# Will this change to a Trainium2 kernel pass its check?

The kernel runs 3 model parts in a row (pythia, gemma, granited) on the 8 cores of one Trainium2 chip. It is written with Tile and Bass and kept as a source tree under src/, which a build step joins into one file. The check builds it, runs it in the instruction-level simulator with the race detector on, and compares the outputs with a reference. The source before the change passes.

## The change

~~~diff
--- a/src/gemma/down.py
+++ b/src/gemma/down.py
@@ -6,38 +6,50 @@
 from src.gemma.config import COLS, D, NG, NT
 from src.gemma.consts import row_gain
 from src.gemma.oproj import my_share, scale, share
-from src.gemma.plan import allocate_down
+from src.gemma.plan import allocate_down, allocate_sums
 NEXT = 32
 STEP = 6
 ORDER = [(r, g, j) for some in (range(3), (3,)) for g in range(NG) for r in some for j in range(3)]
 def partial(k, t, half):
     return [(k.hid[t, g][:, r, j, :], k.w_down[9 * r + 3 * g + j][half]) for r, g, j in ORDER]
+def accumulated(k, t, half):
+    ps = k.bank("down", [P, COLS])
+    yield from accumulating(k.nc, ps[:], partial(k, t, half), range(STEP - 1, len(ORDER) - 1, STEP))
+    return ps
 def product(k, t):
     nc, send, z = k.nc, k.z_send[t % 2], k.zg[t % 2]
-    steps = range(STEP - 1, len(ORDER), STEP)
-    ps = k.bank("down", [P, COLS])
-    yield from accumulating(nc, ps[:], partial(k, t, 0), steps)
+    ps = yield from accumulated(k, t, 0)
     nc.scalar.copy(send[:], ps[:])
-    k.ex_out.to_mate(lambda rank: k.z_recv[t][:], lambda rank: send[:], k.z_recv[t])
-    ps = k.bank("down", [P, COLS])
-    yield from accumulating(nc, ps[:], partial(k, t, 1), steps)
+    k.ex_z.to_mate(lambda rank: k.z_recv[t][:], lambda rank: send[:], k.z_recv[t])
+    yield
+    ps = yield from accumulated(k, t, 1)
     nc.vector.tensor_tensor(out=z[:], in0=ps[:], in1=k.z_recv[t][:], op=ALU.add)
     my_share(k, t, "z", z[:])
     times(nc, z[:], z[:], k.g_m2[:])
+    yield
 def finish(k, t):
     add_scaled(k.nc, k.out_mine[t][:], k.zg[t % 2][:], scale(k, t, "z"), k.x1[:, t, :])
-    rows, mine, n = k.out_rows[t], k.out_mine[t], 0 if t else NEXT
-    if n:
-        k.ex_out.all_gather(row_halves(lambda rank, part: rows[part, rank, :], mine[0:n]), rows[0:n], n // 2)
-    k.ex_out.root(rows[n:P], mine[n:P], lambda rank: rows[n:P, rank, :])
+    if t:
+        to_root(k, t, 0)
+        return
+    rows, mine = k.out_rows[0], k.out_mine[0][0:NEXT]
+    k.ex_rows.all_gather(row_halves(lambda rank, part: rows[part, rank, :], mine), rows[0:NEXT], NEXT // 2)
+def to_root(k, t, n):
+    rows = k.out_rows[t][n:P]
+    k.ex_rows.root(rows, k.out_mine[t][n:P], lambda rank: rows[:, rank, :])
+def send_rest(k):
+    to_root(k, 0, NEXT)
 def store_tile(k, t):
-    store(k, k.nc.sync, slice(P * t, P * t + P), slice(0, D), k.out_rows[t][:].rearrange("p r c -> p (r c)"))
+    store(k, k.nc.scalar, slice(P * t, P * t + P), slice(0, D), k.out_rows[t][:].rearrange("p r c -> p (r c)"))
 def next_rows(k):
     return k.out_rows[0][0:NEXT].rearrange("p r c -> p (r c)")[:, 0:2048]
+def open_sums(k):
+    allocate_sums(k)
+    row_gain(k, k.g_m2, 1)
+    k.ex_z = open_block(k, "gemma_z", [k.rows["z"], *k.z_recv], 2 * NT, 4)
 def begin(k):
-    k.map.free("xs")
-    k.g_m2 = row_gain(k, k.map.tile("xs", "g_m2", [P, COLS], F32), 1)
     allocate_down(k)
-    k.ex_out = open_block(k, "gemma_out", [k.rows["z"], *k.z_recv, *k.out_rows], 3 * NT + 1, 6)
     return [product(k, t) for t in range(NT)]
+def open_rows(k):
+    k.ex_rows = open_block(k, "gemma_rows", k.out_rows, NT + 1, 3)
 
--- a/src/gemma/oproj.py
+++ b/src/gemma/oproj.py
@@ -13,7 +13,7 @@
     nc.tensor.matmul(ps[:], k.tok[t]["mine"][:, i : i + 1], k.consts.ident32[:], start=True, stop=True)
     row = k.row[n][32 * t : 32 * t + 1, :]
     nc.scalar.copy(row, ps[:])
-    block = k.ex_out if n == "z" else k.ex_mix
+    block = k.ex_z if n == "z" else k.ex_mix
     block.everyone(k.rows[n][32 * t : 32 * t + 8, :], row, "R p q -> S (R p) q")
 def output_projection(k, t):
     y = k.bank("y", [P, COLS])
--- a/src/gemma/plan.py
+++ b/src/gemma/plan.py
@@ -77,11 +77,16 @@
     for t in tiles:
         for g in range(NG):
             k.hid[t, g] = k.map.tile(f"hid{t}", f"hid{t}{g}", [P, N_CORES // 2, 3, P])
+def allocate_sums(k):
+    m = k.map
+    m.free("xs")
+    k.g_m2 = m.tile("xs", "g_m2", [P, COLS], F32)
+    k.z_recv = [*m.tiles("zr", "z_recv", NT - 1, [P, COLS], F32), m.tile("xs", "z_recv_last", [P, COLS], F32)]
+    k.rows["z"] = m.tile("tok", "rows_z", [P, P], F32)
 def allocate_down(k):
     m = k.map
     k.out_rows = m.tiles("out", "out_rows", NT, [P, N_CORES, COLS])
     k.out_mine = m.tiles("mine", "out_mine", NT, [P, COLS])
     k.zg, k.z_send = (m.tiles("mine", name, 2, [P, COLS], F32) for name in ("zg", "z_send"))
-    k.z_recv = [*m.tiles("zr", "z_recv", NT - 1, [P, COLS], F32), m.tile("xs", "z_recv_last", [P, COLS], F32)]
-    k.row["z"], k.rows["z"] = m.tile("mine", "row_z", [P, P], F32), m.tile("mine", "rows_z", [P, P], F32)
+    k.row["z"] = m.tile("mine", "row_z", [P, P], F32)
 
--- a/src/granited/loads.py
+++ b/src/granited/loads.py
@@ -2,7 +2,7 @@
 from src.common.stream import Batches, Load, whole
 from src.granited.config import E, HID, KCH, LAYERS, OWN
 from src.granited.plan import place
-PLAN = (2, 3, 3, 1, 1, 1, 2, 5, 2, 3, 3, 3, 2, 2)
+PLAN = (2, 3, 3, 1, 1, 1, 1, 1, 5, 2, 6, 4, 1, 2)
 def tile(k, name, layer, shape):
     region = place(name, layer)
     k.map.free(region)
@@ -36,7 +36,7 @@
 def batches(k):
     units = [partial(kc, k, 0)]
     for l in range(LAYERS):
-        units += [partial(load, k, l) for load in (wkv, wq, vc, wo)]
+        units += [partial(load, k, l) for load in ((wq, vc, wo, wkv) if l else (wkv, wq, vc, wo))]
         units += [partial(wgu, k, l, quarter) for quarter in range(4)]
         units += [partial(wd, k, l, a) for a in range(2)]
         units += [partial(kc, k, l + 1)] * (l + 1 < LAYERS)
--- a/src/granited/plan.py
+++ b/src/granited/plan.py
@@ -6,7 +6,7 @@
 SLOTS = (
     (0, 1, 2, 3, 4, 5, 6, 0, 1, 2),
     (3, 7, 4, 5, 6, 0, 1, 2, 8, 9),
-    (10, 12, 13, 14, 11, 3, 7, 4, 5, 6),
+    (10, 12, 13, 14, 3, 7, 4, 5, 6, 0),
 )
 def place(name, layer):
     return f"s{SLOTS[layer][UNITS.index(name)]}"
--- a/src/schedule.py
+++ b/src/schedule.py
@@ -2,7 +2,7 @@
 from src.common.relay import Relay
 from src.gemma import loads as gemma_loads
 from src.gemma import plan as gemma_plan
-from src.gemma.down import begin as down_begin, finish, next_rows, store_tile
+from src.gemma.down import begin as down_begin, finish, next_rows, open_rows, open_sums, send_rest, store_tile
 from src.gemma.gate_up import later_groups
 from src.gemma.heads import first_pair, first_tile, fold_gains, k_and_v, open_kv, second_pair
 from src.gemma.middle import first_group, late_attention
@@ -57,28 +57,35 @@
     k.loads, k.keys_relay = granited_loads.batches(k), Relay(k, "keys", ("pe", "dve", "act"))
     load_small(k)
     k.loads.advance()
-    later_groups(g, k.loads.advance)
+    def behind_second():
+        k.loads.advance()
+        open_sums(g)
+    later_groups(g, behind_second)
     k.loads.advance()
     (p0, p1, p2, p3), steps = down_begin(g), prepare(k)
+    run(p0, 6)
+    g.ex_hid.settle()
+    open_rows(g)
+    run(steps, 1)
     run(p0)
-    g.ex_hid.settle()
-    run(steps, 1)
-    run(p1, 2)
+    run(p1, 1)
     share(g, 0, "z")
-    run(p1, 4)
+    run(p1, 5)
     run(steps)
     finish(g, 0)
     run(p1)
     take_input(k, next_rows(g))
     k.behind_send = {
         (0, "scores"): [lambda: share(g, 1, "z"), lambda: run(p2, 1)],
-        (0, "mix"): [lambda: run(p2, 4), lambda: finish(g, 1), lambda: run(p2, 1), lambda: store_tile(g, 0)],
-        (0, "x"): [lambda: run(p2)],
-        (0, "hid"): [lambda: run(p3, 1), lambda: share(g, 2, "z"), lambda: run(p3, 5), lambda: store_tile(g, 1)],
-        (0, "out"): [lambda: run(p3, 4), lambda: finish(g, 2), lambda: run(p3), k.loads.advance],
-        (1, "scores"): [lambda: share(g, 3, "z")],
-        (1, "mix"): [lambda: finish(g, 3), lambda: store_tile(g, 2)],
-        (1, "hid"): [lambda: store_tile(g, 3), g.ex_out.settle],
+        (0, "mix"): [lambda: send_rest(g), lambda: run(p2, 4), lambda: finish(g, 1), lambda: run(p2, 1)],
+        (0, "x"): [lambda: run(p2), k.loads.advance],
+        (0, "hid"): [lambda: run(p3, 1), lambda: share(g, 2, "z"), lambda: run(p3, 5), lambda: store_tile(g, 0)],
+        (0, "out"): [lambda: run(p3), k.loads.advance],
+        (1, "scores"): [lambda: finish(g, 2), lambda: share(g, 3, "z")],
+        (1, "mix"): [lambda: store_tile(g, 1)],
+        (1, "hid"): [lambda: store_tile(g, 2)],
+        (2, "scores"): [lambda: finish(g, 3)],
+        (2, "hid"): [lambda: store_tile(g, 3), g.ex_z.settle, g.ex_rows.settle],
     }
     first_layer(k)
     return k
~~~

## Review

The diff splits the block ex_out of src/gemma/down.py into a z block and a row block with new opening points, and in src/gemma/plan.py it allocates g_m2 and z_recv in a new function and moves rows_z from region mine to tok. Which tiles lie in regions xs and tok of src/gemma/plan.py before allocate_sums runs?

~~~text
$ cat -n src/gemma/plan.py | sed -n '1,80p'
1	from src.common.arena import Map
2	from src.common.base import F32, N_CORES, P
3	from src.common.layer import Layer
4	from src.gemma.config import COLS, D, HD, KD, NG, NT, T
5	def begin(program, ins, out):
6	    k = Layer(program, Map(program.arena, "gemma"), ins, out)
7	    m, k.w_down, k.hid = k.map, [], {}
8	    k.ga_raw = m.tile("first", "ga_raw", [P, KD])
9	    k.g2_raw = m.tile("first", "g2_raw", [1, 2, COLS])
10	    k.gm_raw = m.tile("first", "gm_raw", [P, 2])
11	    k.gr_raw = m.tile("first", "gr_raw", [16, 2])
12	    k.junk = m.tile("first", "junk", [P, COLS])
13	    k.sx, k.sx_eps, k.ra = (m.tile("first", name, [P, NT], F32) for name in ("sx", "sx_eps", "ra"))
14	    k.ga = m.tile("first", "ga", [P, KD], F32)
15	    k.xs = m.tile("xs", "xs", [P, NT, COLS])
16	    k.wq = m.tile("w_qkv", "wq", [P, KD, HD])
17	    k.wk = m.tile("w_qkv", "wk", [P, KD, P])
18	    k.wv = m.tile("w_qkv", "wv", [P, KD, P])
19	    k.wo = m.tile("wo", "wo", [P, 16, COLS])
20	    k.w_rest = {name: m.tile("wr", f"{name}_rest", [P, 2, k.ins[name].shape[1]]) for name in ("w_gate", "w_up")}
21	    k.w_all = {(name, 0): m.tile("w0", f"{name}0", [P, 16, 384]) for name in ("w_gate", "w_up")}
22	    return k
23	def allocate_attention(k):
24	    m = k.map
25	    k.xT = [m.tile(name, name, [P, KD, 256]) for name in ("xT0", "xT1")]
26	    k.k_raw = m.tiles("qkv", "k_raw", 2, [P, 2, 256])
27	    k.v = m.tiles("qkv", "v", 2, [P, 2, 2, P])
28	    k.kT = m.tiles("qkv", "kT", 2, [P, 2, 256])
29	    k.rot_raw = m.tile("qkv", "rot_raw", [P, 2, NT, P])
30	    k.cs = m.tile("qkv", "cs", [P, 3, T])
31	    k.rot = m.tile("qkv", "rot", [P, 2, NT, P])
32	    k.tmp_k = m.tiles("qkv", "tmp_k", 2, [P, 2, 256])
33	    k.tmp_q = m.tiles("qkv", "tmp_q", 2, [P, 2, P])
34	    k.q_raw = m.tiles("qkv", "q_raw", 2, [P, 2, P])
35	    k.k_mine = m.tiles("q", "k_mine", 2, [P, 256])
36	    k.v_mine = m.tiles("q", "v_mine", 2, [P, 2, P])
37	    k.qT = m.tiles("q", "qT", NT, [P, 2, P])
38	    k.mix = m.tiles("q", "mix", NT, [P, 2, P])
39	    k.mixT = m.tiles("mixT", "mixT", NT, [P, N_CORES, 2, P])
40	    k.junk_x = m.tile("att", "junk_x", [P, D])
41	    k.mask = m.tile("low", "mask", [P, 3, P])
42	    k.att = [
43	        {
44	            "th": m.tile("att", f"th{i}", [P, 384], F32),
45	            "p": m.tile("att", f"p{i}", [P, 384]),
46	            "pT": m.tile("att", f"pT{i}", [P, 384]),
47	            "st": m.tile("low", f"st{i}", [P, 8], F32),
48	        }
49	        for i in range(2)
50	    ]
51	    k.row = {n: m.tile("low", f"row_{n}", [P, P], F32) for n in "yx"}
52	    k.rows = {n: m.tile("low", f"rows_{n}", [P, P], F32) for n in "yx"}
53	    k.zeros = m.tile("low", "zeros", [P, 256])
54	def allocate_mlp(k):
55	    m = k.map
56	    k.g_a2 = m.tile("low", "g_a2", [P, COLS], F32)
57	    k.yg = m.tiles("yg", "yg", NT, [P, COLS], F32)
58	    both = [(m.tile("h2", f"h_main{t}", [P, 16, P]), m.tile("h2", f"h_rest{t}", [P, 2, P])) for t in range(NT)]
59	    k.h_main, k.h_rest = zip(*both)
60	    k.tok = [
61	        {
62	            "mine": m.tile("tok", f"mine{t}", [P, 8], F32),
63	            "r": m.tile("tok", f"r{t}", [P, 8], F32),
64	        }
65	        for t in range(NT)
66	    ]
67	    k.x1 = m.tile("x1", "x1", [P, NT, COLS])
68	    k.x1T = [(m.tile("x1T", f"x1T{t}", [P, 2, P]), m.tile("x1T", f"x1r{t}", [16, 2, P])) for t in range(NT)]
69	    k.r2 = m.tile("mlp", "r2", [P, NT, P], F32)
70	    k.diag = m.tile("low", "diag", [P, P], F32)
71	    gate = m.tile("mlp", "gate", [P, 3, P], F32)
72	    gelu, up = m.tiles("mlp", "gelu", 2, [P, 3, P]), m.tiles("mlp", "up", 1, [P, 3, P])
73	    up.append(m.tile("low", "up1", [P, 3, P]))
74	    k.gu = [{"gate": gate, "gelu": gelu[i], "up": up[i]} for i in range(2)]
75	    k.hid_mine = m.tiles("mlp", "hid_mine", 3, [P, 3, P])
76	def allocate_hidden(k, tiles):
77	    for t in tiles:
78	        for g in range(NG):
79	            k.hid[t, g] = k.map.tile(f"hid{t}", f"hid{t}{g}", [P, N_CORES // 2, 3, P])
80	def allocate_down(k):
~~~

src/gemma/plan.py showed xs alone in region xs from line 15, and tok holding mine and r at lines 60-66; region placement is elsewhere. Following open_sums and behind_second in the diff of src/schedule.py: what runs around later_groups, and in which order do begin, run and settle stand?

~~~text
$ cat -n src/schedule.py | sed -n '1,80p'
1	from src.common.order import run
2	from src.common.relay import Relay
3	from src.gemma import loads as gemma_loads
4	from src.gemma import plan as gemma_plan
5	from src.gemma.down import begin as down_begin, finish, next_rows, store_tile
6	from src.gemma.gate_up import later_groups
7	from src.gemma.heads import first_pair, first_tile, fold_gains, k_and_v, open_kv, second_pair
8	from src.gemma.middle import first_group, late_attention
9	from src.gemma.oproj import share
10	from src.granited import loads as granited_loads
11	from src.granited import plan as granited_plan
12	from src.granited.config import LAYERS
13	from src.granited.consts import load_small
14	from src.granited.layers import first_layer, layer, prepare, take_input
15	from src.pythia import loads as pythia_loads
16	from src.pythia import plan as pythia_plan
17	from src.pythia.down import down as pythia_down
18	from src.pythia.head import head
19	from src.pythia.second import second
20	from src.pythia.up import up_beside_attention, up_rest
21	def pythia_stages(program, ins, out):
22	    k = pythia_plan.begin(program, ins, out)
23	    k.loads = pythia_loads.batches(k)
24	    k.loads.advance()
25	    head(k)
26	    second(k)
27	    k.loads.advance()
28	    up_beside_attention(k)
29	    up_rest(k)
30	    return k
31	def pythia_to_gemma(program, p, ins, out):
32	    parts = pythia_down(p)
33	    run(parts, 1)
34	    k = gemma_plan.begin(program, ins, out)
35	    k.loads = gemma_loads.batches(k)
36	    k.loads.advance()
37	    p.beside = fold_gains(k)
38	    run(parts, 1)
39	    k.x = p.y
40	    gemma_plan.allocate_attention(k)
41	    k.loads.advance()
42	    open_kv(k)
43	    first_tile(k)
44	    run(parts, 1)
45	    k.loads.advance(p.last_sum)
46	    run(parts)
47	    first_pair(k)
48	    k_and_v(k)
49	    p.sums.settle()
50	    return k
51	def gemma_stages(k):
52	    second_pair(k)
53	    late_attention(k)
54	    first_group(k)
55	def gemma_to_granited(program, g, ins, out):
56	    k = granited_plan.begin(program, ins, out)
57	    k.loads, k.keys_relay = granited_loads.batches(k), Relay(k, "keys", ("pe", "dve", "act"))
58	    load_small(k)
59	    k.loads.advance()
60	    later_groups(g, k.loads.advance)
61	    k.loads.advance()
62	    (p0, p1, p2, p3), steps = down_begin(g), prepare(k)
63	    run(p0)
64	    g.ex_hid.settle()
65	    run(steps, 1)
66	    run(p1, 2)
67	    share(g, 0, "z")
68	    run(p1, 4)
69	    run(steps)
70	    finish(g, 0)
71	    run(p1)
72	    take_input(k, next_rows(g))
73	    k.behind_send = {
74	        (0, "scores"): [lambda: share(g, 1, "z"), lambda: run(p2, 1)],
75	        (0, "mix"): [lambda: run(p2, 4), lambda: finish(g, 1), lambda: run(p2, 1), lambda: store_tile(g, 0)],
76	        (0, "x"): [lambda: run(p2)],
77	        (0, "hid"): [lambda: run(p3, 1), lambda: share(g, 2, "z"), lambda: run(p3, 5), lambda: store_tile(g, 1)],
78	        (0, "out"): [lambda: run(p3, 4), lambda: finish(g, 2), lambda: run(p3), k.loads.advance],
79	        (1, "scores"): [lambda: share(g, 3, "z")],
80	        (1, "mix"): [lambda: finish(g, 3), lambda: store_tile(g, 2)],
~~~

The diff frees region xs earlier and puts rows_z in region tok; src/gemma/plan.py names regions without offsets. Which lines of src place or free regions?

~~~text
$ grep -rnE 'def (free|tile|tiles|place|region)|map\.free|m\.free|"(xs|tok|zr|mine|out|low|wo|w_qkv|wr|w0|s11|s14|s10)"|SLOTS|open_block|settle' src
src/main.py:9:def tile_stack_pythia_gemma_granited_kernel(tc, ins, outs):
src/pythia/sums.py:4:from src.common.exchange import open_block
src/pythia/sums.py:18:    k.sums = open_block(k, "pythia_sums", [g.recv for g in k.groups] + k.y, 2 * len(k.groups), 6)
src/pythia/down.py:33:    k.rest_block.settle()
src/pythia/down.py:43:            k.map.free(region)
src/pythia/head.py:22:def tile_group(k, i, a, b, gains):
src/pythia/attention.py:3:from src.common.exchange import open_block
src/pythia/attention.py:55:    k.rest_block = open_block(k, "pythia_rest", [k.mixR], 1, 1)
src/pythia/second.py:10:def tile_two(k, work):
src/pythia/second.py:38:def tile_three(k, work):
src/schedule.py:49:    p.sums.settle()
src/schedule.py:64:    g.ex_hid.settle()
src/schedule.py:78:        (0, "out"): [lambda: run(p3, 4), lambda: finish(g, 2), lambda: run(p3), k.loads.advance],
src/schedule.py:81:        (1, "hid"): [lambda: store_tile(g, 3), g.ex_out.settle],
src/schedule.py:93:        block.settle()
src/gemma/down.py:2:from src.common.exchange import open_block, row_halves
src/gemma/down.py:38:    k.map.free("xs")
src/gemma/down.py:39:    k.g_m2 = row_gain(k, k.map.tile("xs", "g_m2", [P, COLS], F32), 1)
src/gemma/down.py:41:    k.ex_out = open_block(k, "gemma_out", [k.rows["z"], *k.z_recv, *k.out_rows], 3 * NT + 1, 6)
src/gemma/plan.py:15:    k.xs = m.tile("xs", "xs", [P, NT, COLS])
src/gemma/plan.py:16:    k.wq = m.tile("w_qkv", "wq", [P, KD, HD])
src/gemma/plan.py:17:    k.wk = m.tile("w_qkv", "wk", [P, KD, P])
src/gemma/plan.py:18:    k.wv = m.tile("w_qkv", "wv", [P, KD, P])
src/gemma/plan.py:19:    k.wo = m.tile("wo", "wo", [P, 16, COLS])
src/gemma/plan.py:20:    k.w_rest = {name: m.tile("wr", f"{name}_rest", [P, 2, k.ins[name].shape[1]]) for name in ("w_gate", "w_up")}
src/gemma/plan.py:21:    k.w_all = {(name, 0): m.tile("w0", f"{name}0", [P, 16, 384]) for name in ("w_gate", "w_up")}
src/gemma/plan.py:41:    k.mask = m.tile("low", "mask", [P, 3, P])
src/gemma/plan.py:47:            "st": m.tile("low", f"st{i}", [P, 8], F32),
src/gemma/plan.py:51:    k.row = {n: m.tile("low", f"row_{n}", [P, P], F32) for n in "yx"}
src/gemma/plan.py:52:    k.rows = {n: m.tile("low", f"rows_{n}", [P, P], F32) for n in "yx"}
src/gemma/plan.py:53:    k.zeros = m.tile("low", "zeros", [P, 256])
src/gemma/plan.py:56:    k.g_a2 = m.tile("low", "g_a2", [P, COLS], F32)
src/gemma/plan.py:62:            "mine": m.tile("tok", f"mine{t}", [P, 8], F32),
src/gemma/plan.py:63:            "r": m.tile("tok", f"r{t}", [P, 8], F32),
src/gemma/plan.py:70:    k.diag = m.tile("low", "diag", [P, P], F32)
src/gemma/plan.py:73:    up.append(m.tile("low", "up1", [P, 3, P]))
src/gemma/plan.py:82:    k.out_rows = m.tiles("out", "out_rows", NT, [P, N_CORES, COLS])
src/gemma/plan.py:83:    k.out_mine = m.tiles("mine", "out_mine", NT, [P, COLS])
src/gemma/plan.py:84:    k.zg, k.z_send = (m.tiles("mine", name, 2, [P, COLS], F32) for name in ("zg", "z_send"))
src/gemma/plan.py:85:    k.z_recv = [*m.tiles("zr", "z_recv", NT - 1, [P, COLS], F32), m.tile("xs", "z_recv_last", [P, COLS], F32)]
(77 lines in all)
~~~

src/schedule.py:60-81 showed the old order, with down_begin at line 62 before ex_hid.settle at line 64, and src/gemma/down.py:41 that the old ex_out was opened in down_begin; the grep named common/exchange as the home of open_block, but did not show placement. How does open_block count sends and reserve semaphores, and what does settle wait for?

~~~text
$ cat -n src/common/exchange.py | sed -n '1,80p'
1	import concourse.bass as bass
2	from src.common.base import GROUP, N_CORES
3	from src.common.routes import BY_XOR, TO_ROOT, arms, engines, route
4	RING = 59
5	class Exchange:
6	    def __init__(self, tc):
7	        self.tc, self.blocks = tc, []
8	def open_block(k, name, outs, arrivals, lanes):
9	    blocks = k.exchange.blocks
10	    blocks.append(Block(k.exchange.tc, name, outs, arrivals, lanes, first=not blocks))
11	    return blocks[-1]
12	class Block:
13	    def __init__(self, tc, name, outs, arrivals, lanes, first):
14	        self.tc = tc
15	        n = RING if first else arrivals + lanes
16	        self.block = tc.collective(replica_groups=GROUP, shared_outs=[o[:] for o in outs], sems=n, stream=name)
17	        self.cc = self.block.__enter__()
18	        slots = list(self.cc.sems)[n - arrivals - lanes :]
19	        self.arrivals, self.lanes = slots[:arrivals], slots[arrivals:]
20	        self.unread = []
21	        self.expected = {}
22	    def arrival(self):
23	        sem = self.arrivals.pop(0)
24	        self.expected[id(sem)] = 0
25	        return sem
26	    def landed(self, sem, acquire):
27	        return self.cc.wait_inc(sem, self.expected.pop(id(sem)), acquire=[a[:] for a in acquire])
28	    def _lane(self):
29	        lane = self.lanes.pop(0)
30	        self.lanes.append(lane)
31	        while any(u[0] is lane for u in self.unread):
32	            self.settle_oldest()
33	        return lane
34	    def settle_oldest(self):
35	        lane = self.unread[0][0]
36	        mine = [u for u in self.unread if u[0] is lane]
37	        self.unread = [u for u in self.unread if u[0] is not lane]
38	        count = sum(u[1] for u in mine)
39	        sources = [source for u in mine for source in u[2]]
40	        self.cc.wait_inc(lane, count, acquire_for_writing=sources, block_collective=True)
41	    def settle(self, keep=0):
42	        while len(self.unread) > keep:
43	            self.settle_oldest()
44	    def release(self, tile):
45	        while any(source.tensor.name == tile[:].tensor.name for u in self.unread for source in u[2]):
46	            self.settle_oldest()
47	    def _sent(self, lane, count, sources):
48	        if self.block is not None:
49	            self.block.__exit__(None, None, None)
50	            self.block = None
51	        self.unread.append((lane, count, sources))
52	    def broadcast(self, dst, src, to=None, **pattern):
53	        arrived, lane = to or self.arrivals.pop(0), self._lane()
54	        inc = self.cc.remote_dma_broadcast_einops(dst, src, remote_sem=arrived, local_sem=lane, **pattern)
55	        self._sent(lane, self.tc.nc.gpsimd.remote_dma_broadcast_local_sem_inc, [src])
56	        if to is None:
57	            self.cc.wait_inc(arrived, inc, acquire=[dst])
58	        else:
59	            self.expected[id(to)] += inc
60	    def everyone(self, dst, src, pattern):
61	        self.broadcast(dst, src, repeat=pattern)
62	    def direct(self, sends, landing, packets=None):
63	        arrived, lane = self.arrivals.pop(0), self._lane()
64	        due, sent = [], set()
65	        for rank, chip in arms(self.tc):
66	            due = due or arriving(sends, chip)
67	            mine = [(route(chip[rank], chip[to], mask), chip[to], dst, src) for to, mask, dst, src in sends(rank, chip)]
68	            self.cc.remote_dma_fused([transfer(*one, arrived, packets) for one in mine], local_sem=lane)
69	            sent.add(sum(engines(mask) for mask, *_ in mine))
70	            if len(set(due)) > 1 and due[rank]:
71	                self.cc.wait_inc(arrived, due[rank], acquire=[landing[:]])
72	        (count,) = sent
73	        self._sent(lane, count, [src for *_, src in mine])
74	        if len(set(due)) == 1:
75	            self.cc.wait_inc(arrived, due[0], acquire=[landing[:]])
76	    def to_mate(self, dst, src, landing):
77	        self.direct(lambda rank, chip: [(rank ^ 1, None, dst(rank), src(rank))], landing)
78	    def pair(self, slots, src, landing):
79	        two = lambda rank: ((rank ^ 1, 0x00FF), (rank, 0xFF00))
80	        self.direct(lambda rank, chip: [(to, mask, slots[rank & 1], src) for to, mask in two(rank)], landing)
~~~

The previous grep showed that src/gemma/plan.py places tiles by region name only. Which lines under src/common define the arena, the map, the region offsets and the free of a region, where xs, tok, zr and the granited slots are set?

~~~text
$ grep -rnE 'class |def |"xs"|xs=|"zr"|"s1[0-9]"|"tok"' src/common
src/common/handover.py:2:def store(k, queue, rows, cols, tile):
src/common/handover.py:4:def own_columns(k, dst, rows, width):
src/common/handover.py:6:def share_tokens(block, rows, mine):
src/common/reduce.py:3:class ColumnSums:
src/common/reduce.py:4:    def __init__(self, block, recv):
src/common/reduce.py:6:    def send(self, part):
src/common/reduce.py:10:    def add(self, nc, scratch, residual, out):
src/common/reduce.py:19:    def share(self, mine, rows, first):
src/common/reduce.py:24:class TokenSums:
src/common/reduce.py:25:    def __init__(self, k, block, recv, region):
src/common/reduce.py:36:    def send(self, part):
src/common/reduce.py:38:    def sum(self, use, residual, out):
src/common/layer.py:5:class Program:
src/common/layer.py:6:    def __init__(self, tc, sbuf, psum):
src/common/layer.py:10:    def rank(self, engine):
src/common/layer.py:14:class Layer:
src/common/layer.py:15:    def __init__(self, program, bytes_and_banks, ins, out):
src/common/arena.py:4:def tile_bytes(shape, dtype):
src/common/arena.py:9:def by_slice(steps, tiles):
src/common/arena.py:11:class Arena:
src/common/arena.py:12:    def __init__(self, sbuf, psum):
src/common/arena.py:15:    def bank(self, n, shape, dtype=F32, name="ps"):
src/common/arena.py:18:class Map:
src/common/arena.py:19:    def __init__(self, arena, layer):
src/common/arena.py:23:    def _reserve(self, region, name, size):
src/common/arena.py:29:    def tile(self, region, name, shape, dtype=BF16):
src/common/arena.py:32:    def tiles(self, region, name, n, shape, dtype=BF16):
src/common/arena.py:34:    def turn(self, region, name, shape, dtype=BF16, n=2):
src/common/arena.py:42:    def free(self, *regions):
src/common/arena.py:47:    def bank(self, use, shape, dtype=F32):
src/common/stream.py:4:class Load(NamedTuple):
src/common/stream.py:7:def whole(tile, source):
src/common/stream.py:9:def in_steps(tile, source, step):
src/common/stream.py:12:class Stream:
src/common/stream.py:13:    def __init__(self, tc):
src/common/stream.py:17:    def section(self, name, loads, after=None):
src/common/stream.py:33:    def beside(self, queue, dst, src):
src/common/stream.py:35:class Batches:
src/common/stream.py:36:    def __init__(self, stream, name, units, plan):
src/common/stream.py:39:    def advance(self, after=None):
(121 lines in all)
~~~

src/common/exchange.py:14-51 showed that a block leaves its collective at the first send, that its semaphores number arrivals plus lanes except in the first block, which takes RING, and that lane waits pay for sources. The other grep gave src/common/arena.py:19-47 but no offsets. Where are the offsets of xs, tok, zr and the granited slots, and where do banks come from?

~~~text
$ grep -rnE '\bxs\b|\bzr\b|\btok\b|s14|s11|"gemma|"granited|"down"|BANKS|from src.common.(plan|arena)|REGION' src
src/main.py:6:SPECS = {"pythia": pythia_spec, "gemma": gemma_spec, "granited": granited_spec}
src/pythia/down.py:22:    banks = [k.bank("down", [P, CW]) for _ in range(2)]
src/pythia/down.py:32:    k.down_relay, k.beside = Relay(k, "down", ("pe", "act")), {}
src/pythia/plan.py:1:from src.common.arena import Map, by_slice
src/schedule.py:87:    g = pythia_to_gemma(program, p, ins["gemma"], outs[1])
src/schedule.py:89:    r = gemma_to_granited(program, g, ins["granited"], outs[2])
src/gemma/down.py:18:    ps = k.bank("down", [P, COLS])
src/gemma/down.py:22:    ps = k.bank("down", [P, COLS])
src/gemma/down.py:38:    k.map.free("xs")
src/gemma/down.py:39:    k.g_m2 = row_gain(k, k.map.tile("xs", "g_m2", [P, COLS], F32), 1)
src/gemma/down.py:41:    k.ex_out = open_block(k, "gemma_out", [k.rows["z"], *k.z_recv, *k.out_rows], 3 * NT + 1, 6)
src/gemma/plan.py:1:from src.common.arena import Map
src/gemma/plan.py:6:    k = Layer(program, Map(program.arena, "gemma"), ins, out)
src/gemma/plan.py:15:    k.xs = m.tile("xs", "xs", [P, NT, COLS])
src/gemma/plan.py:60:    k.tok = [
src/gemma/plan.py:62:            "mine": m.tile("tok", f"mine{t}", [P, 8], F32),
src/gemma/plan.py:63:            "r": m.tile("tok", f"r{t}", [P, 8], F32),
src/gemma/plan.py:85:    k.z_recv = [*m.tiles("zr", "z_recv", NT - 1, [P, COLS], F32), m.tile("xs", "z_recv_last", [P, COLS], F32)]
src/gemma/middle.py:43:    k.ex_hid = open_block(k, "gemma_hid", list(k.hid.values()), 12, 5)
src/gemma/loads.py:53:    return Batches(k.stream, "gemma", first + units, (5, 1, 2, 2, 4, 1))
src/gemma/heads.py:19:    k.ex_kv = open_block(k, "gemma_kv", [*k.k_raw, *k.v], 4, 4)
src/gemma/heads.py:29:        own_columns(k, k.xs[:, t, :], k.x[t], COLS)
src/gemma/heads.py:73:    k.ex_mix = open_block(k, "gemma_mix", [*k.mixT, *k.rows.values()], 12, 6)
src/gemma/heads.py:90:    k.ex_h = open_block(k, "gemma_h", [*k.h_main, *k.h_rest], 8, 4)
src/gemma/oproj.py:9:    square_sum(k.nc, values, k.junk[:, 0 : values.shape[1]], ROOT_D, k.tok[t]["mine"][:, i : i + 1])
src/gemma/oproj.py:13:    nc.tensor.matmul(ps[:], k.tok[t]["mine"][:, i : i + 1], k.consts.ident32[:], start=True, stop=True)
src/gemma/oproj.py:27:    r = k.tok[t]["r"][:, 2 * MEANS.index(n) : 2 * MEANS.index(n) + 2]
src/gemma/oproj.py:33:    add_scaled(k.nc, k.x1[:, t, :], k.yg[t][:], r, k.xs[:, t, :])
src/common/layer.py:1:from src.common.arena import Arena
src/common/arena.py:2:from src.common.plan import ALIGN, BANKS, REGIONS, check
src/common/arena.py:20:        self.arena, self.regions, self.banks = arena, REGIONS[layer], BANKS.get(layer, {})
src/common/consts.py:1:from src.common.arena import Map
src/common/plan.py:11:REGIONS = {
src/common/plan.py:21:    "gemma": {
src/common/plan.py:28:        **stack(190240, x1T=4096, mlp=8288, tok=928, first=2176, xs=2304, x1=2656),
src/common/plan.py:32:        **stack(112896, zr=3840),
src/common/plan.py:34:    "granited": {
src/common/plan.py:43:        **stack(73728, s10=8192, s11=8192),
src/common/plan.py:44:        **stack(92160, s12=8192, s13=8192, s14=8192),
src/common/plan.py:53:    "pythia: res part0 y part1 spare recv sum late, gemma: w_qkv first xT0 wo wr w0 qkv mixT q att xs",
(66 lines in all)
~~~

The grep placed the offsets in src/common/plan.py: tok and xs at line 28, zr at line 32, granited s11 and s14 at lines 43-44, and a text at line 53 that lists regions of pythia and gemma together. Do these lines show who shares bytes with zr, tok, xs and slots s0 to s14?

~~~text
$ cat -n src/common/plan.py | sed -n '1,80p'
1	SBUF_BYTES = 212480
2	ALIGN = 32
3	def stack(at, **sizes):
4	    out = {}
5	    for name, size in sizes.items():
6	        assert size % ALIGN == 0, (name, size)
7	        out[name] = (at, size)
8	        at += size
9	    assert at <= SBUF_BYTES, (out, at)
10	    return out
11	REGIONS = {
12	    "shared": stack(210688, shared=1792),
13	    "pythia": {
14	        **stack(0, wup=51200, hmT=20480, head=89600),
15	        **stack(161280, att=28960, hid=10240, mix=3072, early=4480, late=2656),
16	        **stack(0, res=10560, part0=5120),
17	        **stack(16384, y=20480),
18	        **stack(64512, part1=5120, spare=4096),
19	        **stack(94720, dn=66560, recv=20480, sum=7680),
20	    },
21	    "gemma": {
22	        **stack(36864, w_qkv=18432, xT0=9216, xT1=9216, wo=9216, wr=9216, w0=24576, qkv=18432, mixT=16384, q=8192),
23	        **stack(184320, low=5920, att=12384),
24	        **stack(159744, h2=18432, yg=4608),
25	        **stack(0, w1=24576),
26	        **stack(135168, w2=24576),
27	        **stack(36864, hid0=9216, hid1=9216, hid2=9216, hid3=9216),
28	        **stack(190240, x1T=4096, mlp=8288, tok=928, first=2176, xs=2304, x1=2656),
29	        **stack(24576, down1=12288),
30	        **stack(159744, out=18432),
31	        **stack(82944, mine=9216),
32	        **stack(112896, zr=3840),
33	    },
34	    "granited": {
35	        **stack(116736, kv_raw=4096, kv=4096, s0=8192, small=2048),
36	        **stack(0, s1=8192, s2=8192, s3=8192),
37	        **stack(135168, s4=8192, s5=8192, s6=8192),
38	        **stack(36864, act=6144, xm=2048),
39	        **stack(46080, gain=2048, recv2=3968, xt=1024),
40	        **stack(55296, s7=8192),
41	        **stack(64512, s8=8192),
42	        **stack(24576, s9=8192, rows=4096),
43	        **stack(73728, s10=8192, s11=8192),
44	        **stack(92160, s12=8192, s13=8192, s14=8192),
45	        **stack(178176, recv=6144, const=18304),
46	        **stack(184320, gain_rows=4096),
47	    },
48	}
49	LIVE = (
50	    "pythia: wup hmT head att hid mix early late",
51	    "pythia: wup hmT dn att hid mix early late",
52	    "pythia: res part0 y part1 spare dn recv sum hid mix late, gemma: w_qkv wo wr first",
53	    "pythia: res part0 y part1 spare recv sum late, gemma: w_qkv first xT0 wo wr w0 qkv mixT q att xs",
54	    "pythia: y, gemma: w_qkv first xT0 xT1 h2 wo wr w0 qkv mixT q low att xs",
55	    "gemma: w_qkv first xT1 h2 yg wo wr w0 qkv mixT q low att tok xs x1",
56	    "gemma: w1 hid0 hid1 hid2 hid3 h2 yg wo wr w0 mixT low x1T mlp tok first xs x1",
57	    "gemma: w1 down1 hid0 hid1 hid2 hid3 h2 wo wr w0 w2 low x1T mlp tok first xs x1, granited: kv_raw kv s0 small,"
58	    "shared: shared",
59	    "gemma: down1 hid0 hid1 hid2 hid3 wo w0 out mine tok first xs x1,"
60	    "granited: kv_raw kv s0 small s1 s2 s3 s4 s5 s6 const recv",
61	    "gemma: down1 hid1 hid2 hid3 wo zr out mine tok first xs x1,"
62	    "granited: kv_raw kv s0 small s1 s2 s3 s4 s5 s6 const recv act xm",
63	    "gemma: down1 hid2 hid3 wo zr out mine tok first xs x1,"
64	    "granited: kv_raw kv s0 small s1 s2 s3 s4 s5 s6 const recv act xm gain recv2 xt",
65	    "gemma: down1 hid3 wo zr out mine tok first xs x1,"
66	    "granited: kv_raw kv s0 small s1 s2 s3 s4 s5 s6 s7 const recv act xm gain recv2 xt",
67	    "gemma: out mine tok first xs x1, granited: kv_raw kv s0 small s1 s2 s3 s4 s5 s6 s7 s8 s9 s10 s12 s13 s14 const"
68	    " recv act xm gain recv2 xt, shared: shared",
69	    "granited: kv_raw kv s0 small s1 s2 s3 s4 s5 s6 s7 s8 s9 rows s10 s11 s12 s13 s14 const recv act xm gain recv2 xt",
70	)
71	BANKS = {
72	    "pythia": {
73	        "warm": (3,), "ga": (6,), "rot": (2,), "norm": (4, 5, 6, 7), "norm3": (6, 7, 6), "qkv": (0, 1, 2, 3, 4, 5),
74	        "qkt": (0, 1, 5, 6), "scores": (2,), "probs": (3,), "values": (7,), "mix": (6,), "bup": (6,),
75	        "up": (4, 5, 0, 1), "down": (0, 1, 2, 3), "sums": (4, 5),
76	    },
77	    "gemma": {
78	        "xT": (0, 1, 6), "k": (2,), "v": (3,), "rot": (7,), "q": (4, 5),
79	        "scores": (2, 7, 6, 6), "probs": (3, 1, 1, 1), "mix": (3, 7, 7, 7),
80	        "gain": (0, 2), "warm": (4, 5, 5, 5), "row": (*9 * (1,), 0, 0, 0), "y": (2, 3), "mean_y": (0,), "mean_x": (6,), "x1T": (0, 7),
~~~

src/common/plan.py:22 places w0 at 92160 to 116736, and line 32 places zr at 112896 inside its end; lines 43-44 put s14 at 108544 to 116736 over zr, and s11 over mine. Hazards: zr early over w0, s14 over zr, k.bank reuse (down, row) with moved finish and share, granited slot order, blocks and relays. Which banks does src/granited take, and which callers run the behind_send hooks?

~~~text
$ grep -rnE '^        "[a-zA-Z0-9_]+": ?\(|behind_send|behind\b|w_all|w_rest|UNITS|SLOTS|"scores"|"z"|, "x"\)|, "mix"\)|, "out"\)|, "hid"\)|k\.bank\(' src/granited
src/granited/layers.py:4:from src.granited.attention import attention, behind
src/granited/layers.py:39:    behind(k, l, "mix")
src/granited/layers.py:43:    behind(k, l, "x")
src/granited/layers.py:47:    behind(k, l, "hid")
src/granited/layers.py:54:        behind(k, l, "out")
src/granited/norm.py:8:    g = k.bank("small", [128, BATCH])
src/granited/norm.py:33:    ms = k.bank("small", [128, parts[0].shape[1]])
src/granited/config.py:14:        "w_q": (None, None, ALL),
src/granited/config.py:15:        "w_k": (None, None, ALL),
src/granited/config.py:16:        "w_v": (None, None, ALL),
src/granited/config.py:17:        "k_past": (None, None, ALL, None, None),
src/granited/config.py:18:        "v_past": (None, None, ALL, None, None),
src/granited/config.py:19:        "w_o": (None, None, ALL),
src/granited/config.py:20:        "w_gate": (None, None, ALL),
src/granited/config.py:21:        "w_up": (None, None, ALL),
src/granited/config.py:22:        "w_down": (None, None, ALL),
src/granited/mlp.py:9:    ps = k.bank("mm", [128, 2, 128])
src/granited/mlp.py:34:    ht = k.bank("mm", [128, 128], BF16)
src/granited/mlp.py:45:    ps = k.bank("mm", [128, 2, BATCH])
src/granited/consts.py:34:    turn = k.bank("small", [128, 2])
src/granited/consts.py:51:    ps = k.bank("mm", [128, KCH, n], BF16)
src/granited/plan.py:5:UNITS = ("kc", "wq", "vc", "wo", "wgu0", "wgu1", "wgu2", "wgu3", "wd0", "wd1")
src/granited/plan.py:6:SLOTS = (
src/granited/plan.py:12:    return f"s{SLOTS[layer][UNITS.index(name)]}"
src/granited/plan.py:15:    m, c, k.streamed, k.behind_send = k.map, {}, {}, {}
src/granited/attention.py:9:def behind(k, l, what):
src/granited/attention.py:10:    for step in k.behind_send.get((l, what), ()):
src/granited/attention.py:15:    ps = k.bank("mm", [128, 3, BATCH])
src/granited/attention.py:24:    ps = k.bank("mm", [128, GRP, BATCH])
src/granited/attention.py:25:    ps_k = k.bank("small", [128, BATCH])
src/granited/attention.py:31:    qx, kt, ps = k.const["qx"], k.const["kt"], k.bank("s", [128, 2, 512])
src/granited/attention.py:63:    vx = k.bank("small", [128, E], BF16)
src/granited/attention.py:70:        pt = k.bank("mm", [128, 2, 128], BF16)
src/granited/attention.py:79:    ptx, mix = k.const["ptx"], k.bank("mm", [128, E])
src/granited/attention.py:95:    behind(k, l, "scores")
src/granited/attention.py:111:    mt = k.bank("mm", [64, 128], BF16)
src/granited/residual.py:9:    ps = k.bank("mm", [128, 2, BATCH], BF16)
src/granited/residual.py:16:    ps, (wo,) = k.bank("mm", [128, 2, BATCH]), of(k, l, "wo")
src/granited/residual.py:39:    rows = k.bank("mm", [BATCH, 2, 128], BF16)
src/granited/keys.py:11:    banks = [k.bank("kt", [128, 8, 128], BF16) for _ in range(min(2, len(blocks)))]
~~~

src/common/plan.py:1-80 ended inside the bank table, so the gemma entries for down and mean_z, and the granited entries, are still unseen. Which banks do down, mean_z, row and the granited attention uses have in the rest of that table?

~~~text
$ cat -n src/common/plan.py | sed -n '79,130p'
79	        "scores": (2, 7, 6, 6), "probs": (3, 1, 1, 1), "mix": (3, 7, 7, 7),
80	        "gain": (0, 2), "warm": (4, 5, 5, 5), "row": (*9 * (1,), 0, 0, 0), "y": (2, 3), "mean_y": (0,), "mean_x": (6,), "x1T": (0, 7),
81	        "r2": (6,), "unit": (4, 5, 2, 3), "unit_relay": (2, 3, 4, 5, 0, 1), "mean_z": (4,),
82	        "down": (6, 7, 6, 7, 5, 0, 5, 0),
83	    },
84	    "granited": {"s": (6,), "kt": (5, 0, 5, 0, 6, 7, 6, 7, 5, 0, 5, 0), "mm": (1, 2, 3), "small": (4,)},
85	}
86	def check():
87	    for line in LIVE:
88	        used = []
89	        for part in line.split(","):
90	            layer, names = part.strip().split(":")
91	            used += [(*REGIONS[layer][name], f"{layer} {name}") for name in names.split()]
92	        used.sort()
93	        for (a, size, one), (b, _, other) in zip(used, used[1:]):
94	            assert a + size <= b, f"{one} overlaps {other}: {line}"
~~~

src/common/plan.py:81-84 put gemma mean_z and granited small both in bank 4, while src/granited/attention.py:63 takes small for vx and line 95 runs the scores hooks, where the diff now puts finish. Is vx still to be read when those hooks run?

~~~text
$ cat -n src/granited/attention.py | sed -n '52,112p'
52	        k.loads.advance(k.last_rotated)
53	    v.tensor_mul(
54	        c["qx"][:, 0 : 32 * BATCH].rearrange("p (b f) -> p b f", f=32)[:, :, 0:GRP],
55	        rot[:].rearrange("p g b -> p b g"), r[:].unsqueeze(2).to_broadcast([128, BATCH, GRP]),
56	    )
57	    v.tensor_mul(c["kt"][:, :, 128:129], rot_k[:].unsqueeze(2), r[:].unsqueeze(2))
58	    return qkv, r
59	def new_values(k, qkv, r):
60	    vrep = act(k, "vrep", [128, BATCH, GRP])
61	    spread = lambda t: t.unsqueeze(2).to_broadcast([64, BATCH, GRP])
62	    k.nc.gpsimd.tensor_mul(vrep[64:128], spread(qkv[64:128, 2, :]), spread(r[64:128, :]))
63	    vx = k.bank("small", [128, E], BF16)
64	    k.nc.tensor.transpose(vx[:], vrep[64:128].rearrange("p b g -> p (b g)"), k.consts.ident[64:128, 64:128])
65	    return vx
66	def spread_probs(k, p):
67	    v, s, t, ident, ptx = k.nc.vector, k.nc.scalar, k.nc.tensor, k.consts.ident, k.const["ptx"]
68	    blocks = ptx[:, :, 0 : 16 * 32].rearrange("p a (b f) -> p a b f", f=32)
69	    for cc in range(2):
70	        pt = k.bank("mm", [128, 2, 128], BF16)
71	        for h in range(2):
72	            for b2 in range(2):
73	                t.transpose(pt[64 * b2 : 64 * b2 + 64, h, :], p[:, cc, 64 * h : 64 * h + 64], ident[:])
74	        src = pt[:].rearrange("p h (b x g) -> p h b x g", x=2, g=GRP)
75	        even = v.tensor_copy(blocks[0:64, 2 * cc : 2 * cc + 2, :, 0:4], src[0:64, :, :, 0])
76	        odd = s.copy(blocks[64:128, 2 * cc : 2 * cc + 2, :, 4:8], src[64:128, :, :, 1])
77	        apart(k.tc, odd, even, "one PSUM bank, but different quadrants")
78	def value_matmuls(k, vc):
79	    ptx, mix = k.const["ptx"], k.bank("mm", [128, E])
80	    for cc in range(2):
81	        for h in range(2):
82	            for i in range(4):
83	                for j in range(4):
84	                    b1, c4 = 4 * j + i, 2 * h + cc
85	                    lo = 32 * b1 - 8 * i
86	                    probs, values = ptx[:, 2 * cc + h, lo : lo + 32], vc[:, b1, E * c4 : E * c4 + E]
87	                    first, last = (cc, h, i) == (0, 0, 0), (cc, h, i) == (1, 1, 3)
88	                    blockwise(k.nc, mix[32 * j : 32 * j + 32, :], probs, values, first, last)
89	    return mix
90	def attention(k, l, xt, gain, wkv):
91	    v, s, t = k.nc.vector, k.nc.scalar, k.nc.tensor
92	    qkv, r = projections(k, l, xt, gain, wkv)
93	    s_ps = scores(k)
94	    vx = new_values(k, qkv, r)
95	    behind(k, l, "scores")
96	    bias, sums, pn, tot, rinv, pr = (small(k, name, 1) for name in ("bias", "sums", "pn", "tot", "rinv", "pr"))
97	    row_shift(k.nc, bias[:], s_ps[:, :, 0:129])
98	    p = act(k, "p", [128, 2, 128])
99	    exp_rows(k.nc, p[:], s_ps[:, :, 0:128], bias[:], total=sums[:])
100	    exp_rows(k.nc, pn[:], s_ps[:, 0, 128:129], bias[:])
101	    spread_probs(k, p)
102	    v.tensor_add(tot[:], sums[:], pn[:])
103	    v.reciprocal(rinv[:], tot[:])
104	    v.tensor_mul(pr[:], pn[:], rinv[:])
105	    vxp = act(k, "vxp", [128, E], F32)
106	    v.tensor_scalar(out=vxp[:], in0=vx[:], scalar1=pr[:], scalar2=None, op0=ALU.mult)
107	    s.preload_act_table(ACTF.Sqrt)
108	    mix = value_matmuls(k, *of(k, l, "vc"))
109	    mixn = act(k, "mixn", [128, E])
110	    add_scaled(k.nc, mixn[:], mix[:], rinv[:], vxp[:])
111	    mt = k.bank("mm", [64, 128], BF16)
112	    gate = t.transpose(mt[:], mixn[:], k.consts.ident[:])
~~~

src/granited/attention.py:94-106 showed that vx is still to be read: it is written in bank 4 before the scores hooks and read by vector at line 106 after them. finish, which calls scale, is moved into those hooks by the diff. Does scale in src/gemma/oproj.py take the mean_z bank at that moment, and with which engines?

~~~text
$ cat -n src/gemma/oproj.py | sed -n '1,45p'
1	from src.common.base import P
2	from src.common.matmul import accumulating, transposed
3	from src.common.norms import gain, rstd_pow, square_sum
4	from src.common.vector import add_scaled, times
5	from src.gemma.config import COLS, EPS, ROOT_D
6	MEANS = "yxz"
7	def my_share(k, t, n, values):
8	    i = MEANS.index(n)
9	    square_sum(k.nc, values, k.junk[:, 0 : values.shape[1]], ROOT_D, k.tok[t]["mine"][:, i : i + 1])
10	def share(k, t, n):
11	    nc, i = k.nc, MEANS.index(n)
12	    ps = k.bank("row", [1, P])
13	    nc.tensor.matmul(ps[:], k.tok[t]["mine"][:, i : i + 1], k.consts.ident32[:], start=True, stop=True)
14	    row = k.row[n][32 * t : 32 * t + 1, :]
15	    nc.scalar.copy(row, ps[:])
16	    block = k.ex_out if n == "z" else k.ex_mix
17	    block.everyone(k.rows[n][32 * t : 32 * t + 8, :], row, "R p q -> S (R p) q")
18	def output_projection(k, t):
19	    y = k.bank("y", [P, COLS])
20	    yield from accumulating(k.nc, y[:], [(k.mixT[t][:, i // 2, i % 2, :], k.wo[:, i, :]) for i in range(16)], (7,))
21	    my_share(k, t, "y", y[:])
22	    times(k.nc, k.yg[t][:], y[:], k.g_a2[:])
23	def scale(k, t, n):
24	    nc, eight = k.nc, slice(32 * t, 32 * t + 8)
25	    ps = k.bank("mean_" + n, [P, 1])
26	    nc.tensor.matmul(ps[:], k.rows[n][eight, :], k.consts.ones32[eight, 0:1], start=True, stop=True)
27	    r = k.tok[t]["r"][:, 2 * MEANS.index(n) : 2 * MEANS.index(n) + 2]
28	    nc.vector.tensor_scalar_add(r[:, 0:1], ps[:], EPS)
29	    rstd_pow(k, r[:, 1:2], r[:, 0:1])
30	    return r[:, 1:2]
31	def residual(k, t):
32	    r = scale(k, t, "y")
33	    add_scaled(k.nc, k.x1[:, t, :], k.yg[t][:], r, k.xs[:, t, :])
34	    my_share(k, t, "x", k.x1[:, t, :])
35	def mlp_input(k, t):
36	    nc = k.nc
37	    main = k.x1[:, t, 0:256].rearrange("p (m j) -> p j m", j=2)
38	    rest = k.x1[:, t, 256:288].rearrange("p (m j) -> p j m", j=2)
39	    ps = transposed(k, "x1T", [P, 2, P], [main[:, j, :] for j in range(2)])
40	    ps_rest = transposed(k, "x1T", [16, 2, P], [rest[:, j, :] for j in range(2)])
41	    a, b = k.x1T[t]
42	    for j in range(2):
43	        gain(nc, "dve", a[:, j, :], ps[:, j, :], k.gm[:, j : j + 1])
44	    k.ex_h.everyone(k.h_main[t][:].rearrange("p (R j) q -> p R j q", j=2), a[:], "R p j q -> S p R j q")
45	    for j in range(2):
~~~

src/gemma/oproj.py:23-28 showed that scale takes mean_z, has the tensor engine write it and vector read it, so finish at (1, scores) re-takes bank 4 between vx and its reader. How does bank in src/common/arena.py replace a tile: does it free the older one, or make the new one wait for its readers?

~~~text
$ cat -n src/common/arena.py | sed -n '1,55p'
1	from src.common.base import BF16, BYTES, F32
2	from src.common.plan import ALIGN, BANKS, REGIONS, check
3	BANK_BYTES = 2048
4	def tile_bytes(shape, dtype):
5	    size = BYTES[dtype]
6	    for n in shape[1:]:
7	        size *= n
8	    return (size + ALIGN - 1) // ALIGN * ALIGN
9	def by_slice(steps, tiles):
10	    return [(tile, i) for (a, b), tile in zip(steps, tiles) for i in range(b - a)]
11	class Arena:
12	    def __init__(self, sbuf, psum):
13	        check()
14	        self.sbuf, self.psum, self.made = sbuf, psum, 0
15	    def bank(self, n, shape, dtype=F32, name="ps"):
16	        self.made += 1
17	        return self.psum.tile(list(shape), dtype, name=f"{name}_{self.made}", offset=n * BANK_BYTES)
18	class Map:
19	    def __init__(self, arena, layer):
20	        self.arena, self.regions, self.banks = arena, REGIONS[layer], BANKS.get(layer, {})
21	        self.used, self.turns = dict.fromkeys(self.regions, 0), {}
22	        self.calls = dict.fromkeys(self.banks, 0)
23	    def _reserve(self, region, name, size):
24	        start, room = self.regions[region]
25	        at = self.used[region]
26	        assert at + size <= room, (region, name, at, size, room)
27	        self.used[region] = at + size
28	        return start + at
29	    def tile(self, region, name, shape, dtype=BF16):
30	        at = self._reserve(region, name, tile_bytes(shape, dtype))
31	        return self.arena.sbuf.tile(list(shape), dtype, name=name, offset=at)
32	    def tiles(self, region, name, n, shape, dtype=BF16):
33	        return [self.tile(region, f"{name}{i}", shape, dtype) for i in range(n)]
34	    def turn(self, region, name, shape, dtype=BF16, n=2):
35	        size = tile_bytes(shape, dtype)
36	        if (region, name) not in self.turns:
37	            self.turns[region, name] = [self._reserve(region, name, n * size), size, 0]
38	        at, room, count = ring = self.turns[region, name]
39	        assert size <= room, (region, name, size, room)
40	        ring[2] += 1
41	        return self.arena.sbuf.tile(list(shape), dtype, name=name, offset=at + count % n * room)
42	    def free(self, *regions):
43	        for region in regions:
44	            self.used[region] = 0
45	            for key in [k for k in self.turns if k[0] == region]:
46	                del self.turns[key]
47	    def bank(self, use, shape, dtype=F32):
48	        banks = self.banks[use]
49	        n = banks[self.calls[use] % len(banks)]
50	        self.calls[use] += 1
51	        return self.arena.bank(n, shape, dtype, use)
~~~

src/common/arena.py:15-17 and 47-51 showed that bank makes a new PSUM tile at a fixed offset and counts no release; the lines did not show whether the library makes it wait for the old tile's readers or cuts them off. Does the check stop on vx against mean_z in bank 4?

## Verdict

1. The change moves finish of tiles 2 and 3 to the scores hooks of granited layers 1 and 2, and it opens the z block early.
2. src/granited/attention.py:94 writes vx into bank small before line 95 runs the hooks; vector reads vx at line 106. src/common/plan.py:81 and 84 give mean_z and small the same bank 4.
3. finish calls scale. src/gemma/oproj.py:25-28 takes mean_z, has the tensor engine write it and vector read it. The old finish calls stood in the mix and out hooks or before the layers, and the scores hooks held only share and down steps, in banks 0 and 5 there. Now mean_z is taken between vx and its reader.
4. src/common/arena.py:15-17 places by offset alone. Likely Tile makes the mean_z matmul wait until vx is released after line 106, while vector reaches line 106 only after the line 28 read, which waits for that matmul: a cycle. If the library did not wait, the result would be a bad read; that side was not read.
5. Open: zr (112896 to 116736) lies in gemma w0 (92160 to 116736) and is now allocated earlier; the w0 readers were not read. s14 (108544 to 116736) also covers zr, and its load time was not read.
6. Open: arrival counts, the stream order of the layer weights, and the shift of store_tile to the scalar queue. tok holds 256 + 512 = 768 of 928 bytes, so it fits. Bank 4 weighs most.

Forecast: deadlock.

## The check

~~~text
tile_stack_pythia_gemma_granited.py: 50 modules, 2545 lines
E   concourse.bass_interp.DeadlockException: Deadlock detected!
E   Tile wgu2_2_15009 (needed by I-17652, InstRemoteWaitInc from src/common/stream.py:26) is waiting for a slot of tag 'offset=135168 bytes=8192 bufs=1 align_bytes=32' of pool 'sbuf' (bufs=1); all of that tag's slots are held by vc_1_13920.
E   Tile mean_z_234_14747 (needed by I-14748, InstMatmult from src/gemma/oproj.py:26) is waiting for a slot of tag 'offset=8192 bytes=2048 bufs=1 align_bytes=32' of pool 'psum' (bufs=1); all of that tag's slots are held by small_233_14745.
E   If the tiles on a line above must be live at the same time, raise bufs= for their tag or give some of them another tag.
E   If tiles on the same bytes must be live at the same time, give one of them other bytes, for example with offset= or a larger ring window.
Core 0 deadlocked waiting for tile slot wgu2_2_15009 (space=SB, bytes=1048576, tag=Some("offset=135168 bytes=8192 bufs=1 align_bytes=32_sbuf_95")) in I-17652
Core 0 deadlocked waiting for tile slot mean_z_234_14747 (space=PSUM, bytes=262144, tag=Some("offset=8192 bytes=2048 bufs=1 align_bytes=32_psum_98")) in I-14748
(cores stuck: [0]; every core's waits and its program are in check.log)
1 failed
~~~

## Finding the cause

The message puts mean_z of src/gemma/oproj.py:26 behind the small tile in psum offset 8192, which is bank 4, as the attention lines suggested. src/granited/layers.py:39-54 holds the mix, x, hid and out hooks. Which of them run with no small tile awaiting a reader, and do mix and hid run in layer 2?

~~~text
$ cat -n src/granited/layers.py | sed -n '1,80p'
1	from src.common.base import ACTF
2	from src.common.exchange import open_block
3	from src.common.handover import own_columns
4	from src.granited.attention import attention, behind
5	from src.granited.config import LAYERS, OWN
6	from src.granited.consts import (
7	    build_early, build_late, build_patterns, build_rotations, gain_tile, transpose_rows, zero_backgrounds,
8	)
9	from src.granited.keys import BLOCKS, join_kv, key_blocks
10	from src.granited.mlp import down, mlp
11	from src.granited.residual import add_and_gather, finish, open_output, project_out, transpose_own
12	def prepare(k):
13	    build_early(k)
14	    build_patterns(k)
15	    zero_backgrounds(k)
16	    k.gains = transpose_rows(k, k.gain_rows[:], "const", "gains")
17	    build_rotations(k)
18	    build_late(k)
19	    yield
20	    key_blocks(k, 0, BLOCKS[:2])
21	    key_blocks(k, 0, BLOCKS[2:])
22	    k.loads.advance()
23	    k.wkv = join_kv(k, 0)
24	def take_input(k, x):
25	    k.gain_a = gain_tile(k, "g_a", 0)
26	    k.ex = open_block(k, "granited", list(k.recv.values()), 4 * LAYERS - 1, 2)
27	    k.nc.scalar.preload_act_table(ACTF.Sqrt)
28	    k.xt = transpose_rows(k, x, "xt", "xt_in")
29	    own_columns(k, k.own[:], x, OWN)
30	def first_layer(k):
31	    mg = attention(k, 0, k.xt, k.gain_a, k.wkv)
32	    k.xr = transpose_own(k)
33	    behind_attention(k, 0, mg)
34	def layer(k, l):
35	    gain = gain_tile(k, "g_a", l)
36	    wkv = join_kv(k, l)
37	    behind_attention(k, l, attention(k, l, k.xt, gain, wkv))
38	def behind_attention(k, l, mg):
39	    behind(k, l, "mix")
40	    gain = gain_tile(k, "g_m", l)
41	    ps = project_out(k, l, mg)
42	    k.xr = add_and_gather(k, ps, k.xr, k.recv["xm", l % 2])
43	    behind(k, l, "x")
44	    if l == LAYERS - 1:
45	        open_output(k)
46	    hg = mlp(k, l, k.recv["xm", l % 2], gain)
47	    behind(k, l, "hid")
48	    if l + 1 < LAYERS:
49	        key_blocks(k, l + 1, BLOCKS[:2])
50	    ps = down(k, l, hg)
51	    if l + 1 < LAYERS:
52	        k.xt = k.recv["xa", l % 2]
53	        k.xr = add_and_gather(k, ps, k.xr, k.xt)
54	        behind(k, l, "out")
55	        key_blocks(k, l + 1, BLOCKS[2:])
56	    else:
57	        finish(k, ps, k.xr)
~~~

The message also names wgu2_2 at offset 135168 waiting for vc_1, which is slot s4. This look takes the waits and stuck lines of check.log: do they name only the mean_z slot as the root, or a second cycle around the layer 2 loads?

~~~text
$ grep -rnE 'I-14748|I-14745|vc_1_|wgu2_2_15009|small_233' check.log
4:Core 0, ins I-14749, InstTensorScalarPtr from src/gemma/oproj.py:28 deadlocked waiting for instruction I-14748, InstMatmult from src/gemma/oproj.py:26 to complete in instruction I-14749
11:Core 0, ins I-14899, InstMatmult from src/gemma/oproj.py:13 deadlocked waiting for instruction I-14748, InstMatmult from src/gemma/oproj.py:26 to start in instruction I-14899
831:Core 0, ins I-15338, InstMatmult from src/common/matmul.py:16 deadlocked waiting for instruction I-14748, InstMatmult from src/gemma/oproj.py:26 to start in instruction I-15338
835:Core 0, ins I-15339, InstMatmult from src/common/matmul.py:16 deadlocked waiting for instruction I-14748, InstMatmult from src/gemma/oproj.py:26 to start in instruction I-15339
838:Core 0, ins I-15340, InstMatmult from src/common/matmul.py:16 deadlocked waiting for instruction I-14748, InstMatmult from src/gemma/oproj.py:26 to start in instruction I-15340
841:Core 0, ins I-15341, InstMatmult from src/common/matmul.py:16 deadlocked waiting for instruction I-14748, InstMatmult from src/gemma/oproj.py:26 to start in instruction I-15341
845:Core 0, ins I-15342, InstMatmult from src/common/matmul.py:16 deadlocked waiting for instruction I-14748, InstMatmult from src/gemma/oproj.py:26 to start in instruction I-15342
849:Core 0, ins I-15343, InstMatmult from src/common/matmul.py:16 deadlocked waiting for instruction I-14748, InstMatmult from src/gemma/oproj.py:26 to start in instruction I-15343
853:Core 0, ins I-15344, InstMatmult from src/common/matmul.py:16 deadlocked waiting for instruction I-14748, InstMatmult from src/gemma/oproj.py:26 to start in instruction I-15344
857:Core 0, ins I-15345, InstMatmult from src/common/matmul.py:16 deadlocked waiting for instruction I-14748, InstMatmult from src/gemma/oproj.py:26 to start in instruction I-15345
861:Core 0, ins I-15346, InstMatmult from src/common/matmul.py:16 deadlocked waiting for instruction I-14748, InstMatmult from src/gemma/oproj.py:26 to start in instruction I-15346
863:Core 0, ins I-15347, InstMatmult from src/common/matmul.py:16 deadlocked waiting for instruction I-14748, InstMatmult from src/gemma/oproj.py:26 to start in instruction I-15347
867:Core 0, ins I-15348, InstMatmult from src/common/matmul.py:16 deadlocked waiting for instruction I-14748, InstMatmult from src/gemma/oproj.py:26 to start in instruction I-15348
871:Core 0, ins I-15349, InstMatmult from src/common/matmul.py:16 deadlocked waiting for instruction I-14748, InstMatmult from src/gemma/oproj.py:26 to start in instruction I-15349
876:Core 0, ins I-15350, InstMatmult from src/common/matmul.py:16 deadlocked waiting for instruction I-14748, InstMatmult from src/gemma/oproj.py:26 to start in instruction I-15350
880:Core 0, ins I-15351, InstMatmult from src/common/matmul.py:16 deadlocked waiting for instruction I-14748, InstMatmult from src/gemma/oproj.py:26 to start in instruction I-15351
[cut]
~~~

The lines read in src/granited/attention.py began at 52, so the start of projections is unseen. How does behind run the hooks, and where is a small bank taken before line 63?

~~~text
$ cat -n src/granited/attention.py | sed -n '1,52p'
1	from src.common.base import ACTF, ALU, BF16, F32
2	from src.common.matmul import accumulate, blockwise
3	from src.common.order import apart
4	from src.common.softmax import exp_rows, row_shift
5	from src.common.vector import add_scaled
6	from src.granited.config import BATCH, E, GRP, KCH
7	from src.granited.loads import of
8	from src.granited.norm import gram, mean_square, rstd, scaled_input, small
9	def behind(k, l, what):
10	    for step in k.behind_send.get((l, what), ()):
11	        step()
12	def act(k, name, shape, dtype=BF16):
13	    return k.map.turn("act", name, shape, dtype, n=1)
14	def qkv_matmuls(k, xg, wq, wkv, between):
15	    ps = k.bank("mm", [128, 3, BATCH])
16	    for c in range(KCH):
17	        for j in range(2):
18	            w = wq[:, c, 128 * j : 128 * j + 128]
19	            blockwise(k.nc, ps[:, j, :], w, xg[:, c, :], c == 0 and j == 0, c == KCH - 1)
20	    mid = between()
21	    accumulate(k.nc, ps[:, 2, :], [(wkv[:, c, :], xg[:, c, :]) for c in range(KCH)], first=False, skip_group_check=True)
22	    return ps, mid
23	def rotate(k, qkv):
24	    ps = k.bank("mm", [128, GRP, BATCH])
25	    ps_k = k.bank("small", [128, BATCH])
26	    for g in range(GRP):
27	        blockwise(k.nc, ps[:, g, :], k.const[f"rot_q{g % 2}"][:], qkv[:, g // 2, :], g == 0, True)
28	    k.last_rotated = accumulate(k.nc, ps_k[:], [(k.const["rot_k"][:], qkv[:, 2, :])])
29	    return ps, ps_k
30	def scores(k):
31	    qx, kt, ps = k.const["qx"], k.const["kt"], k.bank("s", [128, 2, 512])
32	    for i in range(8):
33	        for j in range(4):
34	            for c in range(2):
35	                b, rows = 8 * j + i, slice(64 * c, 64 * c + 64)
36	                lo = 32 * b - 4 * i
37	                out = ps[32 * j : 32 * j + 32, c, 0:129]
38	                blockwise(k.nc, out, qx[rows, lo : lo + 32], kt[rows, b, 0:129], i == 0, i == 7)
39	    return ps
40	def projections(k, l, xt, gain, wkv):
41	    v, s, c = k.nc.vector, k.nc.scalar, k.const
42	    g = gram(k, xt)
43	    xg, parts = scaled_input(k, xt, gain, g, BATCH)
44	    (wq,) = of(k, l, "wq")
45	    ps, ms = qkv_matmuls(k, xg, wq, wkv, lambda: mean_square(k, parts, c["ones"][:]))
46	    r = rstd(k, ms)
47	    qkv = act(k, "qkv", [128, 3, BATCH])
48	    s.copy(qkv[:], ps[:])
49	    s.preload_act_table(ACTF.Exp)
50	    rot, rot_k = rotate(k, qkv)
51	    if l == 0:
52	        k.loads.advance(k.last_rotated)
~~~

The layers lines showed that behind_attention in src/granited/layers.py:38-39 runs the mix hook after attention has returned, in layers 1 and 2 too. The printed lines of check.log show instructions waiting for the mean_z matmul I-14748; the wgu2_2 wait behind vc_1 is a likely consequence. Does finish in the mix hooks clear the check?

The build deadlocks on bank 4, psum offset 8192: mean_z_234 waits for the slot held by small_233. src/common/plan.py:81 and 84 give mean_z and small that one bank. src/granited/attention.py:94 takes small as vx, line 95 runs the scores hooks, and vector reads vx only at line 106. The changed src/schedule.py calls finish(g, 2) at (1, scores) and finish(g, 3) at (2, scores). finish calls scale, whose matmul at src/gemma/oproj.py:26 waits for vx to be released. Vector first has line 28 to do, which waits for that matmul, and only then line 106, which would release vx. The wgu2_2 load waits for vc_1, the layer 1 values read at line 108 after the block, so it is likely a consequence.

~~~diff
--- a/src/schedule.py
+++ b/src/schedule.py
@@ -81,10 +81,10 @@
         (0, "x"): [lambda: run(p2), k.loads.advance],
         (0, "hid"): [lambda: run(p3, 1), lambda: share(g, 2, "z"), lambda: run(p3, 5), lambda: store_tile(g, 0)],
         (0, "out"): [lambda: run(p3), k.loads.advance],
-        (1, "scores"): [lambda: finish(g, 2), lambda: share(g, 3, "z")],
-        (1, "mix"): [lambda: store_tile(g, 1)],
+        (1, "scores"): [lambda: share(g, 3, "z")],
+        (1, "mix"): [lambda: finish(g, 2), lambda: store_tile(g, 1)],
         (1, "hid"): [lambda: store_tile(g, 2)],
-        (2, "scores"): [lambda: finish(g, 3)],
+        (2, "mix"): [lambda: finish(g, 3)],
         (2, "hid"): [lambda: store_tile(g, 3), g.ex_z.settle, g.ex_rows.settle],
     }
     first_layer(k)
~~~

The mean_z tile is then taken after vx has been read, so the bank 4 wait should disappear and the wgu2_2 wait likely goes with it. The kernel likely passes; a remaining risk is zr lying over the end of w0.

~~~text
tile_stack_pythia_gemma_granited.py: 50 modules, 2545 lines
Relative error of output 0 in the simulator: 3.905e-03
Relative error of output 1 in the simulator: 6.814e-03
Relative error of output 2 in the simulator: 7.996e-03
1 passed
~~~

The fix was run again with one part left out at a time (lines of the changed kernel):
- src/schedule.py:84: needed; without it: E   concourse.bass_interp.DeadlockException: Deadlock detected!
- src/schedule.py:87: needed; without it: E   concourse.bass_interp.DeadlockException: Deadlock detected!

## Why

In src/common/plan.py, mean_z (line 81) and small (line 84) share PSUM bank 4. In src/granited/attention.py, line 94 makes vx in small, line 95 runs the scores hooks, and vector reads vx at line 106. The change put finish(g, 2) and finish(g, 3) into those hooks in layers 1 and 2. The message shows the mean_z matmul at src/gemma/oproj.py:26 waiting for small_233's slot; line 28 on vector, written ahead of line 106, waits for that matmul. So vx's last read and the matmul wait for each other. Moving both calls to the mix hooks passed; leaving out either move deadlocked. The wgu2_2 wait also went; the runs do not isolate its cause. In these runs, a finish call between vx's write and its read deadlocked; with every finish call outside that span, the kernel passed.

Read before the verdict: src/gemma/plan.py:1-80, src/schedule.py:1-80, src/common/exchange.py:1-80, src/common/plan.py:1-80, src/common/plan.py:79-130, src/granited/attention.py:52-112, src/gemma/oproj.py:1-45, src/common/arena.py:1-55.
